# Will this change to a Trainium2 kernel pass its check?

The kernel runs 3 model parts in a row (siglip, confl, internlm) on the 8 cores of one Trainium2 chip. It is written with Tile and Bass and kept as a source tree under src/, which a build step joins into one file. The check builds it, runs it in the instruction-level simulator with the race detector on, and compares the outputs with a reference. The source before the change passes.

## The change

~~~diff
--- a/src/schedule.py
+++ b/src/schedule.py
@@ -17,43 +17,42 @@
     sg_attn.attention(e)
     sg_proj.residual_in(e)
     sg_ffn.prepare(e)
-    keep_warm(e, 6, 18)
+    keep_warm(e, 6, 4)
     e.stream.after(e.sg.mixr)
     cache.load_keys(e, range(0, 8))
     sg_proj.project(e)
     cf_load.vectors(e)
     il_load.vectors(e)
-    cf_load.rotary(e)
     e.stream.after(e.sg.hall1)
     cf_load.weights_qkv(e)
     cache.load_values(e, range(0, 2))
-    cache.load_keys(e, range(8, 10))
+    cache.load_keys(e, range(8, 11))
     cf_load.diagonals(e, range(0, 1))
-    keep_warm(e, 7, 1)
+    keep_warm(e, 7, 4)
     sg_ffn.up(e)
     cf_load.diagonals(e, range(1, 2))
     sg_ffn.down(e)
     cf_ffn.prepare(e, "f1", e.cf.f1up, 6)
-    keep_warm(e, 6, 5)
+    keep_warm(e, 7, 6)
     sg_ffn.total(e)
 def confl(e):
     cf_ffn.norm_first(e)
     cf_load.diagonals(e, range(2, 5))
-    cache.turn_keys(e, range(0, 5), by_act=True)
-    keep_warm(e, 5, 4)
+    cache.turn_keys(e, range(0, 4), by_act=True)
+    keep_warm(e, 5, 2)
     e.stream.after(e.cf.hall1)
     cf_load.weights_out(e)
     il_load.angles(e)
     cf_ffn.first(e)
     cf_qkv.prepare(e)
+    cf_load.rotary(e)
     cf_load.diagonals(e, range(5, 7))
-    cache.turn_keys(e, range(5, 8), by_act=True)
+    cache.turn_keys(e, range(4, 6), by_act=True)
     cf_ffn.total(e)
     cf_qkv.normed(e)
     cf_qkv.halo(e)
-    cache.turn_keys(e, range(8, 10), by_act=True)
+    cache.turn_keys(e, range(6, 11), by_act=True)
     cf_load.diagonals(e, range(7, 8))
-    keep_warm(e, 5, 4)
     e.stream.after(e.cf.hall1)
     cf_load.weights_pw1(e, 0)
     cf_load.weights_pw1(e, 1)
@@ -67,7 +66,7 @@
     sg_ffn.send(e)
     cf_proj.project(e)
     e.stream.after(e.cf.mixr)
-    cache.load_keys(e, range(10, 16))
+    cache.load_keys(e, range(11, 16))
     cf_load.weights_ffn2(e)
     sg_ffn.store(e)
     cf_qkv.release(e)
@@ -77,14 +76,14 @@
     conv.taps(e)
     conv.finish(e)
     cf_ffn.norm_second(e)
-    cache.turn_keys(e, range(10, 16))
+    cache.turn_keys(e, range(11, 16))
     il_qkv.merge(e, range(0, 5))
-    keep_warm(e, 5, 4)
+    keep_warm(e, 5, 2)
+    e.stream.after(e.cf.hall1)
+    cache.load_values(e, range(2, 3))
     last.ahead(e)
     il_qkv.merge(e, range(5, 8))
     last.ahead_down(e)
-    e.stream.after(e.cf.recvz)
-    cache.load_values(e, range(2, 3))
     last.others(e)
     last.norm_ahead(e)
     last.others_end(e)
~~~

## Review

The change moves cf_load.rotary, key loads and turns, the values load of range 2 to 3, and several keep_warm counts. What does src/schedule.py show as the order of calls around these places?

~~~text
$ cat -n src/schedule.py | sed -n '1,80p'
1	from src.common import consts
2	from src.common.order import keep_warm
3	from src.confl import attn as cf_attn, conv, ffn as cf_ffn, last, load as cf_load, out as cf_out, proj as cf_proj, qkv as cf_qkv
4	from src.internlm import attn as il_attn, cache, load as il_load, out as il_out, qkv as il_qkv
5	from src.siglip import attn as sg_attn, ffn as sg_ffn, load as sg_load, proj as sg_proj, qkv as sg_qkv
6	def siglip(e):
7	    sg_load.first(e)
8	    e.pid_dve = e.nc.vector.partition_id()
9	    keep_warm(e, 5, 12)
10	    sg_qkv.head(e)
11	    e.pid_pool = e.nc.gpsimd.partition_id()
12	    sg_load.weights(e)
13	    cf_load.weights_ffn1(e)
14	    cf_load.rows(e)
15	    il_load.rows(e)
16	    consts.edges(e)
17	    sg_attn.attention(e)
18	    sg_proj.residual_in(e)
19	    sg_ffn.prepare(e)
20	    keep_warm(e, 6, 18)
21	    e.stream.after(e.sg.mixr)
22	    cache.load_keys(e, range(0, 8))
23	    sg_proj.project(e)
24	    cf_load.vectors(e)
25	    il_load.vectors(e)
26	    cf_load.rotary(e)
27	    e.stream.after(e.sg.hall1)
28	    cf_load.weights_qkv(e)
29	    cache.load_values(e, range(0, 2))
30	    cache.load_keys(e, range(8, 10))
31	    cf_load.diagonals(e, range(0, 1))
32	    keep_warm(e, 7, 1)
33	    sg_ffn.up(e)
34	    cf_load.diagonals(e, range(1, 2))
35	    sg_ffn.down(e)
36	    cf_ffn.prepare(e, "f1", e.cf.f1up, 6)
37	    keep_warm(e, 6, 5)
38	    sg_ffn.total(e)
39	def confl(e):
40	    cf_ffn.norm_first(e)
41	    cf_load.diagonals(e, range(2, 5))
42	    cache.turn_keys(e, range(0, 5), by_act=True)
43	    keep_warm(e, 5, 4)
44	    e.stream.after(e.cf.hall1)
45	    cf_load.weights_out(e)
46	    il_load.angles(e)
47	    cf_ffn.first(e)
48	    cf_qkv.prepare(e)
49	    cf_load.diagonals(e, range(5, 7))
50	    cache.turn_keys(e, range(5, 8), by_act=True)
51	    cf_ffn.total(e)
52	    cf_qkv.normed(e)
53	    cf_qkv.halo(e)
54	    cache.turn_keys(e, range(8, 10), by_act=True)
55	    cf_load.diagonals(e, range(7, 8))
56	    keep_warm(e, 5, 4)
57	    e.stream.after(e.cf.hall1)
58	    cf_load.weights_pw1(e, 0)
59	    cf_load.weights_pw1(e, 1)
60	    cf_load.weights_pw2(e)
61	    cf_qkv.qkv(e)
62	    arrived = cf_attn.attention(e)
63	    cf_proj.window(e)
64	    sg_ffn.turned(e)
65	    keep_warm(e, 5, 6)
66	    arrived(hold=True)
67	    sg_ffn.send(e)
68	    cf_proj.project(e)
69	    e.stream.after(e.cf.mixr)
70	    cache.load_keys(e, range(10, 16))
71	    cf_load.weights_ffn2(e)
72	    sg_ffn.store(e)
73	    cf_qkv.release(e)
74	    conv.gate(e)
75	    il_load.weights_qkv(e)
76	    cf_ffn.prepare(e, "f2", e.cf.f2up, 0)
77	    conv.taps(e)
78	    conv.finish(e)
79	    cf_ffn.norm_second(e)
80	    cache.turn_keys(e, range(10, 16))
~~~

src/schedule.py gives the full order of calls from line 6 to line 80: rotary at line 26 precedes cf_load.weights_qkv, and turn_keys runs in four pieces. What do load_keys, load_values and turn_keys in the cache file do, and on which engines?

~~~text
$ cat -n src/internlm/cache.py | sed -n '1,80p'
1	from src.common.order import aps, banks, sems
2	CHUNKS, RUN = 16, 8
3	def load_keys(e, chunks):
4	    past = e.ins["internlm_k_past"].rearrange("b o s e -> (b o s) e")
5	    for c in chunks:
6	        e.stream.whole((e.il.KT[c], past[c * 1024 : c * 1024 + 1024, :].rearrange("(p j) e -> p j e", j=RUN)))
7	def turn_keys(e, chunks, by_act=False):
8	    nc, A = e.nc, e.A
9	    pe, dv, ac = sems(e, "pe", "dv", "ac")
10	    for c in chunks:
11	        kt, bank = e.il.KT[c], 6 + c % 2
12	        on_act = by_act or c % 2
13	        who = ac if on_act else dv
14	        with e.tc.tile_critical(done={(pe, 1): aps(e.c.ident_b) + banks(e, bank), (who, 1): [kt[:], *banks(e, bank)]}):
15	            ps = A.bf(bank, 8, 128)
16	            for j in range(RUN):
17	                op = nc.tensor.transpose(ps[:, j, :], kt[:, j, :], e.c.ident_b[:])
18	            op.then_inc(pe, 1)
19	            dst = kt[:].rearrange("p b (j a) -> p j b a", j=RUN)
20	            src = ps.rearrange("p j (b a) -> p j b a", b=8)
21	            if on_act:
22	                nc.scalar.wait_ge(pe, 1)
23	                nc.scalar.copy(dst, src).then_inc(ac, 1)
24	            else:
25	                nc.vector.wait_ge(pe, 1)
26	                nc.vector.tensor_copy(dst, src).then_inc(dv, 1)
27	def load_values(e, chunks):
28	    past = e.ins["internlm_v_past"].rearrange("b o s e -> s (b o) e")
29	    e.stream.whole(*[(e.il.V[c], past[:, c * 32 : c * 32 + 32, :]) for c in chunks])
~~~

The load and turn code: load_keys and load_values pass through e.stream, and turn_keys uses PSUM bank 6 plus c modulo 2 inside tile_critical, copying in place over il.KT. Which files does src hold, where stream, sems, banks and the tile placements are likely defined?

~~~text
$ wc -l src/*
     1 src/NAME
   206 src/build.py
    48 src/common/arena.py
   108 src/common/attn.py
    43 src/common/consts.py
    53 src/common/exchange.py
    92 src/common/ffn.py
    23 src/common/fold.py
    99 src/common/norm.py
    45 src/common/order.py
    70 src/common/proj.py
    25 src/common/stream.py
    35 src/confl/attn.py
    13 src/confl/config.py
    70 src/confl/conv.py
    38 src/confl/ffn.py
   237 src/confl/last.py
    60 src/confl/load.py
     9 src/confl/out.py
    84 src/confl/plan.py
    19 src/confl/proj.py
    63 src/confl/qkv.py
    78 src/internlm/attn.py
    29 src/internlm/cache.py
     6 src/internlm/config.py
    14 src/internlm/load.py
    28 src/internlm/out.py
    33 src/internlm/plan.py
    75 src/internlm/qkv.py
    37 src/main.py
   109 src/schedule.py
    51 src/siglip/attn.py
     7 src/siglip/config.py
    27 src/siglip/ffn.py
    23 src/siglip/load.py
    64 src/siglip/norm_in.py
    42 src/siglip/plan.py
    14 src/siglip/proj.py
    57 src/siglip/qkv.py
  2135 total
~~~

The file src/common/order.py is imported at line 1 of src/internlm/cache.py and line 2 of src/schedule.py. What do keep_warm, sems, banks and aps do there, in particular which bank does keep_warm take?

~~~text
$ cat -n src/common/order.py | sed -n '1,80p'
1	from concourse import mybir
2	AF = mybir.ActivationFunctionType
3	SEMS = {
4	    "pe": "PE", "ss": "PE scores", "tt": "PE turned", "pv": "PE mixes", "fp": "PE fill",
5	    "dv": "DVE", "mx": "DVE maxima", "ev": "DVE evacuations", "mo": "DVE mixes",
6	    "ac": "ACT", "pp": "ACT exponentials", "ea": "ACT evacuations", "fe": "ACT fill",
7	    "po": "Pool",
8	}
9	def allocate(tc):
10	    return {n: tc.alloc_semaphore(n) for n in SEMS}
11	def sems(e, *names):
12	    return [e.sem[n] for n in names]
13	class Count:
14	    def __init__(self, sem):
15	        self.sem, self.n = sem, 0
16	    def __call__(self, op):
17	        op.then_inc(self.sem, 1)
18	        self.n += 1
19	        return self.n
20	    def at(self, n=None):
21	        return (self.sem, self.n if n is None else n)
22	    def behind(self, engine):
23	        engine.wait_ge(self.sem, self.n)
24	        return self(engine.nop())
25	def counts(e, *names):
26	    return [Count(e.sem[n]) for n in names]
27	def table(e, func):
28	    return e.nc.scalar.activation(e.c.scrap[:, 1:2], e.c.scrap[:, 0:1], func)
29	def busy(e, bank, n):
30	    ones = e.c.ones_b
31	    for _ in range(n):
32	        op = e.nc.tensor.matmul(e.A.f32(bank, 512), lhsT=ones[:], rhs=ones[:, 0:1].to_broadcast([128, 512]), start=True, stop=True)
33	    return op
34	def keep_warm(e, bank, n, ahead=()):
35	    pe = e.sem["pe"]
36	    with e.tc.tile_critical(done={(pe, 1): [e.c.ones_b[:], *aps(*ahead), *banks(e, bank)]}):
37	        for w in ahead:
38	            op = e.nc.tensor.matmul(e.A.f32(bank, 512), lhsT=e.c.ones_b[:], rhs=w[:], start=True, stop=True)
39	        if n:
40	            op = busy(e, bank, n)
41	        op.then_inc(pe, 1)
42	def aps(*tensors):
43	    return [t[:] for t in tensors]
44	def banks(e, *numbers):
45	    return [e.A.bank[b][:] for b in numbers]
~~~

keep_warm writes the named bank by matmuls and lists it in the critical done table; the file list names plan files. How does src/confl/plan.py place the tiles of rotary, vectors, diagonals and f1up in SBUF?

~~~text
$ cat -n src/confl/plan.py | sed -n '1,80p'
1	from src.common.arena import ACT, BF, CONST, F32, MID, W_A, W_B, W_C
2	from src.confl.config import K, W, WW
3	PLAN = {
4	    "rows": (MID + 8448, [128, 128], BF),
5	    "rows2": (CONST + 768, [128, 128], BF),
6	    "rows3": (MID + 8704, [128, 128], BF),
7	    "cst": (MID + 8960, [128, 2, 4, 32], BF),
8	    "rep": (MID + 9472, [128, 2, 4, 128], BF),
9	    "cols": (CONST + 2432, [128, 128], F32),
10	    "cols2": (CONST + 2944, [128, 36], F32),
11	    "b16": (CONST + 5664, [128, 128], BF),
12	    "taps": (CONST + 3104, [128, 120], F32),
13	    "cos": (CONST + 3584, [128, 512], BF),
14	    "sin": (CONST + 4608, [128, 512], BF),
15	    "f1up": (W_B, [128, K, 512], BF),
16	    "f1down": (W_B + 8192, [128, 4, 1024], BF),
17	    "wqkv": (W_C, [128, K, 384], BF),
18	    "wo": (W_C + 6144, [128, K, 1024], BF),
19	    "pw1a": (W_A + 16384, [128, 4, 2048], BF),
20	    "pw1b": (W_A + 32768, [128, 4, 2048], BF),
21	    "pw2": (W_B, [128, K, 1024], BF),
22	    "f2up": (W_C, [128, K, 512], BF),
23	    "f2down": (W_C + 8192, [128, 4, 1024], BF),
24	    **{f"diag{k}": (MID + 3840 * k, [128, 15, 128], BF) for k in range(8)},
25	    "xf": (ACT, [128, K, W], F32),
26	    "xb": (ACT + 2048, [128, K, W], F32),
27	    "cen": (ACT + 4096, [128, K, WW], F32),
28	    "sq": (ACT + 6592, [128, K, WW], BF),
29	    "h0": (ACT + 7840, [128, 4, W], BF),
30	    "h1": (ACT + 8352, [128, 4, W], BF),
31	    "hall0": (ACT + 9216, [128, 8, 4 * W], BF),
32	    "hall1": (ACT + 13312, [128, 8, 4 * W], BF),
33	    **{f"hid{m}": (ACT + 22528 + 1024 * m, [128, 512], BF) for m in range(4)},
34	    "rall": (ACT + 18432, [128, 8, W], F32),
35	    "xm": (ACT + 50432, [128, K, W], BF),
36	    "cb": (ACT + 51456, [128, K, W], BF),
37	    **{f"send{i}": (ACT + 27648 + 3072 * i, [128, 8, 192 if i < 2 else 128], BF) for i in range(3)},
38	    **{f"recv{i}": (ACT + 36864 + 3072 * i, [128, 8, 192 if i < 2 else 128], BF) for i in range(3)},
39	    "hs": (ACT + 20480, [128, K, 14], F32),
40	    "halo": (ACT + 22528, [128, 10, K, 14], F32),
41	    "qraw": (ACT + 27648, [128, 2, 512], BF),
42	    "k": (ACT + 29696, [128, 512], BF),
43	    "q0": (ACT + 30720, [128, 512], BF),
44	    "q1": (ACT + 48416, [128, 512], BF),
45	    "t1": (ACT + 31744, [128, 2, 512], BF),
46	    "t2": (ACT + 36864, [128, 2, 512], BF),
47	    "v": (ACT + 40960, [128, 4, 2, 65], BF),
48	    "P": (ACT + 9216, [128, 5, 512], BF),
49	    "small": (ACT + 20928, [128, 64], F32),
50	    "PT": (ACT + 31744, [128, 2, 4, 526], BF),
51	    "mixs": (ACT + 42016, [78, 8, 128], BF),
52	    "vT": (ACT + 44064, [128, 512], BF),
53	    "mixr": (ACT + 45088, [78, 8, 128], BF),
54	    "mixT": (ACT + 21184, [128, K, WW], BF),
55	    "xw": (ACT + 31744, [128, K, WW], F32),
56	    "xa": (ACT + 34240, [128, K, WW], F32),
57	    "sig": (ACT + 36736, [128, K, WW], F32),
58	    "u": (ACT + 39232, [128, K, WW], BF),
59	    "cv": (ACT + 27648, [128, K, W], F32),
60	    "hn0": (ACT + 29696, [128, 4, W], BF),
61	    "hn1": (ACT + 30208, [128, 4, W], BF),
62	    "us": (ACT + 40480, [128, K, W], BF),
63	    "xaw": (ACT + 22528, [128, K, WW], BF),
64	    "cbw": (ACT + 23776, [128, K, WW], BF),
65	    "hw0": (ACT + 25024, [128, 4, WW], BF),
66	    "hw1": (ACT + 25664, [128, 4, WW], BF),
67	    "recvx": (W_B, [128, 8, 64], F32),
68	    "recvz": (W_B + 2048, [128, 8, 128], BF),
69	    "xs": (MID + 2048, [128, 8, 64], F32),
70	    "sendz": (MID + 4096, [128, 8, 128], BF),
71	    **{f"hidz{m}": (MID + 6144 + 256 * m, [128, 128], BF) for m in range(4)},
72	    "xz": (MID + 7168, [128, K, 16], F32),
73	    "cenz": (MID + 7680, [128, K, 16], F32),
74	    "cgz": (MID + 29696, [128, K, 16], F32),
75	    "sqz": (MID + 30208, [128, K, 16], BF),
76	    "yz": (MID + 30464, [128, K, 16], BF),
77	    "xmz": (ACT + 46080, [128, K, 16], BF),
78	    "xbz": (ACT + 46336, [128, K, 16], F32),
79	    "yT": (ACT + 25600, [128, K, W], BF),
80	    "yn": (ACT + 48224, [128, 512], BF),
~~~

The placement of il.KT and il.V decides which older tiles the loads may overwrite. Which offsets does src/internlm/plan.py give them?

~~~text
$ cat -n src/internlm/plan.py | sed -n '1,33p'
1	from src.common.arena import BF, CONST, F32, KT, MID, W_A, W_B, W_C
2	OLD = W_A + 32768
3	PLAN = {
4	    "rows": (MID + 11520, [128, 128], BF),
5	    "cols": (CONST + 5952, [128, 16], F32),
6	    "cos": (CONST + 1824, [128, 64], BF),
7	    "sin": (CONST + 1952, [128, 64], BF),
8	    "wqkv": (OLD, [128, 16, 512], BF),
9	    "wo": (W_C + 16384, [128, 16, 256], BF),
10	    **{f"KT{c}": (KT + 2048 * c, [128, 8, 128], BF) for c in range(16)},
11	    **{f"V{c}": (W_A + 8192 * c, [128, 32, 128], BF) for c in range(4)},
12	    "z": (MID + 2048, [128, 8, 128], BF),
13	    "sq": (MID + 4096, [128, 8, 128], BF),
14	    "rowsz": (MID + 6144, [128, 1024], BF),
15	    "mall": (OLD, [128, 8, 256], BF),
16	    "qr": (OLD + 4096, [128, 3, 128], F32),
17	    "t1": (OLD + 5632, [128, 3, 128], F32),
18	    "t2": (OLD + 7168, [128, 3, 128], F32),
19	    "small": (OLD + 8704, [128, 128], F32),
20	    "vb": (OLD + 9216, [128, 128], BF),
21	    "qT": (OLD + 9472, [128, 2, 128], BF),
22	    "st": (OLD + 9984, [128, 2, 128], F32),
23	    "pf": (OLD + 11008, [128, 2, 128], F32),
24	    "pb": (OLD + 12032, [128, 2, 128], BF),
25	    "PT": (OLD + 12544, [128, 2, 128], BF),
26	    "pdiag": (OLD + 13056, [128, 2, 128], BF),
27	    "mixT": (OLD + 13568, [128, 256], BF),
28	    "y2": (OLD + 14080, [128, 256], BF),
29	    "yall": (W_B + 4096, [128, 8, 256], BF),
30	    **{f"w{k}": (W_B + 8192 + 1024 * k, [128, 512], BF) for k in range(8)},
31	    "tmp": (MID + 25600, [128, 2, 512], F32),
32	}
33	ARRIVALS = ("mall", "yall")
~~~

The moved call cf_load.rotary is defined in src/confl/load.py. Which tiles and engines do rotary, vectors, weights and diagonals use there?

~~~text
$ cat -n src/confl/load.py | sed -n '1,60p'
1	from concourse import mybir
2	from src.common import consts
3	from src.common.order import aps, banks, sems
4	from src.common.stream import blocks
5	from src.confl.config import COL2, SCALE, TAPS, VEC, VEC2
6	OP = mybir.AluOpType
7	def rows(e):
8	    s, i = e.cf, e.ins
9	    e.stream.rows(s.rows, [(i["confl_" + n][:], 8, 128) for n in VEC])
10	    e.nc.gpsimd.memset(s.rows2[:], 0.0)
11	    e.stream.rows(s.rows2, [(i["confl_" + n][:], r, 128) for n, r in VEC2])
12	    e.stream.load(s.rows3, [(s.rows3[0:120, :], i["confl_taps"].rearrange("j (k p) -> (j k) p", p=128))])
13	    e.stream.load(s.cst, [(s.cst[:, n, :, :], i["confl_" + c].rearrange("(t p) f -> p t f", p=128)) for n, c in enumerate(("cos", "sin"))])
14	def vectors(e):
15	    nc, s = e.nc, e.cf
16	    consts.columns(e, 7, s.cols, s.rows, 128)
17	    consts.columns(e, 6, s.cols2, s.rows2, 34)
18	    consts.columns(e, 7, s.taps, s.rows3, 120)
19	    nc.vector.tensor_copy(s.b16[:], s.cols[:])
20	    b_q = s.cols2[:, COL2["b_q"] : COL2["b_q"] + 1]
21	    nc.vector.tensor_scalar(b_q, b_q, SCALE, None, op0=OP.mult)
22	def rotary(e):
23	    nc, s, A = e.nc, e.cf, e.A
24	    pe, dv, po = sems(e, "pe", "dv", "po")
25	    done = {(po, 2): aps(s.cst, s.rep), (pe, 2): aps(s.rep, e.c.ident_b) + banks(e, 6, 7), (dv, 2): aps(s.cos, s.sin) + banks(e, 6, 7)}
26	    with e.tc.tile_critical(done=done):
27	        for n, dst in enumerate((s.cos, s.sin)):
28	            for t in range(4):
29	                rep = s.rep[:, n, t, :].rearrange("p (q f) -> p q f", q=4)
30	                op = nc.gpsimd.tensor_copy(rep, s.cst[:, n, t, :].unsqueeze(1).to_broadcast([128, 4, 32]))
31	            op.then_inc(po, 1)
32	            nc.tensor.wait_ge(po, n + 1)
33	            for t in range(4):
34	                op = nc.tensor.transpose(A.bf(6 + n, 4, 128)[:, t, :], s.rep[:, n, t, :], e.c.ident_b[:])
35	            op.then_inc(pe, 1)
36	            nc.vector.wait_ge(pe, n + 1)
37	            nc.vector.tensor_copy(dst[:], A.bf(6 + n, 512)).then_inc(dv, 1)
38	def diagonals(e, blocks):
39	    nc, s, dv = e.nc, e.cf, e.sem["dv"]
40	    with e.tc.tile_critical(done={(dv, 1): aps(*[s.diag[k] for k in blocks], s.taps, e.c.ident_b)}):
41	        for k in blocks:
42	            for j in range(TAPS):
43	                op = nc.vector.tensor_scalar(s.diag[k][:, j, :], e.c.ident_b[:], s.taps[:, 8 * j + k : 8 * j + k + 1], None, op0=OP.mult)
44	        op.then_inc(dv, 1)
45	def weights_ffn1(e):
46	    s, i = e.cf, e.ins
47	    e.stream.whole((s.f1up, blocks(i["confl_w_f1up"])), (s.f1down, blocks(i["confl_w_f1down"])))
48	def weights_qkv(e):
49	    s, i = e.cf, e.ins
50	    e.stream.load(s.wqkv, [(s.wqkv[:, :, j * 128 : (j + 1) * 128], blocks(i["confl_w_" + n])) for j, n in enumerate("qkv")])
51	def weights_out(e):
52	    e.stream.whole((e.cf.wo, blocks(e.ins["confl_w_o"])))
53	def weights_pw1(e, half):
54	    w = (e.cf.pw1a, e.cf.pw1b)[half]
55	    e.stream.whole((w, blocks(e.ins["confl_w_pw1"])[:, 4 * half : 4 * half + 4, :]))
56	def weights_pw2(e):
57	    e.stream.whole((e.cf.pw2, blocks(e.ins["confl_w_pw2"])))
58	def weights_ffn2(e):
59	    s, i = e.cf, e.ins
60	    e.stream.whole((s.f2up, blocks(i["confl_w_f2up"])), (s.f2down, blocks(i["confl_w_f2down"])))
~~~

Plan and load lines showed cst at MID+8960 (512 bytes) and rep at MID+9472 (2048 bytes) inside diag2, MID+7680 to MID+11520; after the change diagonals(2,5) writes diag2 before rotary reads cst. Open hazards: this overlap, banks 6 and 7, V2, waits. Which lib code decides reads of a tensor whose bytes another tensor overwrote?

~~~text
$ grep -rnE 'another tensor|uninit|unwritten|stale|not owned|last writer|last_writer|clobber|overwritten' lib/concourse
(library or docs, not printed)
~~~

rotary now follows cf_qkv.prepare and precedes cf_qkv.qkv. Where does src/confl/qkv.py use banks 6 and 7 and the cos and sin tiles?

~~~text
$ cat -n src/confl/qkv.py | sed -n '1,63p'
1	from concourse import mybir
2	from src.common import fold, norm
3	from src.common.order import aps, banks, busy, sems
4	from src.confl.config import COL, COL2, K, PAD, SCALE, W
5	from src.confl.ffn import vec
6	OP, AF = mybir.AluOpType, mybir.ActivationFunctionType
7	def halo(e):
8	    nc, s = e.nc, e.cf
9	    nc.gpsimd.tensor_copy(s.hs[:, :, 0:PAD], s.xf[:, :, 0:PAD])
10	    nc.gpsimd.tensor_copy(s.hs[:, :, PAD : 2 * PAD], s.xf[:, :, W - PAD : W])
11	    nc.gpsimd.memset(s.halo[:, 0, :, :], 0.0)
12	    nc.gpsimd.memset(s.halo[:, 9, :, :], 0.0)
13	    e.X.gather(s.halo[:, 1:9, :, :].rearrange("p r k t -> p r (k t)"), s.hs[:].rearrange("p k t -> p (k t)"))
14	def prepare(e):
15	    s, c = e.cf, COL["b_a"]
16	    q, k, v = (s.cols2[:, COL2[n] : COL2[n] + 1] for n in ("b_q", "b_k", "b_vln"))
17	    spans = [(0, 128, q, SCALE, q), (128, 128, k, 1.0, k), (256, 128, v, 1.0, None)]
18	    fold.fold(e, s.wqkv, K, spans, vec(s, "g_a"), s.b16[:, c : c + 8], 5, {"b16": s.b16, "cols": [s.cols, s.cols2]})
19	def normed(e):
20	    s = e.cf
21	    norm.center(e, s.xf, s.xm, K, W, 1, s.h, s.sq[:, :, 0:W], [1, 2], {"x": [s.xf, s.xm], "sq": s.sq}, AF.Exp, 5)
22	    e.X.centred(s.hall, s.rall, s.h, e.c.rs[:, 0:W])()
23	    e.nc.gpsimd.memset(s.q0[64:128, :], 0.0)
24	    e.nc.gpsimd.memset(s.q1[0:64, :], 0.0)
25	def qkv(e):
26	    nc, s, A = e.nc, e.cf, e.A
27	    pe, dv, ac = sems(e, "pe", "dv", "ac")
28	    order = ((1, "b_k", 1.0, s.qraw[:, 1, :]), (0, "b_q", SCALE, s.qraw[:, 0, :]), (2, "b_vln", 1.0, s.vT[:]))
29	    done = {
30	        (pe, 5): aps(s.wqkv, s.hall0, s.hall1, e.c.rotT, s.qraw) + banks(e, 3, 4, 5, 6, 7), (pe, 6): aps(e.c.ones_b) + banks(e, 2), (ac, 3): aps(s.qraw, s.vT, s.cols2) + banks(e, 3, 4, 5),
31	        (dv, 5): aps(s.k), (dv, 8): aps(s.q0), (dv, 9): aps(s.q1), (dv, 10): aps(s.rall, s.qraw, s.t1, s.t2, s.cos, s.sin) + banks(e, 3, 4, 5, 6, 7),
32	    }
33	    with e.tc.tile_critical(done=done):
34	        for half, hall in enumerate(s.hall):
35	            for n, (i, _, _, _) in enumerate(order):
36	                for k in range(4):
37	                    lhsT = s.wqkv[:, 4 * half + k, i * 128 : (i + 1) * 128]
38	                    op = nc.tensor.matmul(A.f32(3 + n, 8, 64), lhsT=lhsT, rhs=hall[:, :, k * 64 : (k + 1) * 64], start=half + k == 0, stop=half * k == 3)
39	                if half:
40	                    op.then_inc(pe, 1)
41	        def scaled(n, count):
42	            i, b, scale, out = order[n]
43	            nc.vector.wait_ge(pe, n + 1)
44	            nc.vector.tensor_tensor(A.f32(3 + n, 8, 64), A.f32(3 + n, 8, 64), s.rall[:], OP.mult).then_inc(dv, 1)
45	            nc.scalar.wait_ge(dv, count)
46	            nc.scalar.activation(out, A.f32(3 + n, 512), AF.Identity, bias=s.cols2[:, COL2[b] : COL2[b] + 1], scale=scale).then_inc(ac, 1)
47	        scaled(0, 1)
48	        scaled(1, 2)
49	        for n in range(2):
50	            i = 1 - n
51	            nc.tensor.wait_ge(ac, n + 1)
52	            nc.tensor.matmul(A.f32(6 + n, 512), lhsT=e.c.rotT[:], rhs=s.qraw[:, i, :], start=True, stop=True).then_inc(pe, 1)
53	            nc.vector.wait_ge(ac, n + 1)
54	            nc.vector.tensor_tensor(s.t1[:, i, :], s.qraw[:, i, :], s.cos[:], OP.mult).then_inc(dv, 1)
55	            nc.vector.wait_ge(pe, 4 + n)
56	            nc.vector.tensor_tensor(s.t2[:, i, :], A.f32(6 + n, 512), s.sin[:], OP.mult).then_inc(dv, 1)
57	            nc.vector.wait_ge(dv, 3 * n + 4)
58	            for rows, out in ((slice(0, 64), s.q0), (slice(64, 128), s.q1)) if n else ((slice(0, 128), s.k),):
59	                nc.vector.tensor_tensor(out[rows, :], s.t1[rows, i, :], s.t2[rows, i, :], OP.add).then_inc(dv, 1)
60	        scaled(2, 10)
61	        busy(e, 2, 7).then_inc(pe, 1)
62	def release(e):
63	    e.X.grant("hall", e.cf.hall0, e.cf.hall1, e.cf.rall)
~~~

Banks 6 and 7 in qkv are listed in its done table. Line 176 of lib/concourse/timeline_sim.py names check_uninitialized_reads. Which lines in lib raise the error for reads that belong to another tensor?

~~~text
$ grep -rnE 'check_uninitialized_reads|[Uu]ninitialized (read|memory)|belongs to|was (released|freed)|overlap.kill|reused by|dead tensor|now holds' lib/concourse
(library or docs, not printed)
~~~

The grep pointed to lib/concourse/bass_interp_rust.pyi lines 453 to 465, where a read of bytes of another tensor raises by default. What exactly do lines 450 to 470 say of scope and default?

~~~text
$ cat -n lib/concourse/bass_interp_rust.pyi | sed -n '448,472p'
(library or docs, not printed)
~~~

Beside the overlap, the wait on e.cf.recvz becomes one on e.cf.hall1 before the load of V2. V2 at W_A+16384 lies on pw1a. src/confl/conv.py lists its critical sections, so which section reads pw1a, and is it listed and placed ahead of the moved load?

~~~text
$ cat -n src/confl/conv.py | sed -n '1,70p'
1	from concourse import mybir
2	from src.common import norm, proj
3	from src.common.order import aps, banks, sems, table
4	from src.confl.config import K, PAD, TAPS, W, WW
5	from src.confl.ffn import vec
6	OP, AF = mybir.AluOpType, mybir.ActivationFunctionType
7	class Wide:
8	    def __init__(self, s):
9	        self.cen, self.cb, self.sq = s.cen, s.cbw, s.sq
10	def gate(e):
11	    nc, s, A = e.nc, e.cf, e.A
12	    used = {"x": [s.xa, s.xaw], "out": [[s.hw0], [s.hw1]], "cols": [s.cols]}
13	    norm.ln_columns(e, s.xa, s.xaw, K, WW, vec(s, "g_c"), vec(s, "b_c"), 1, s.hw, Wide(s), [4, 5], used, AF.Sigmoid, spare=6)
14	    pe, dv, ac = sems(e, "pe", "dv", "ac")
15	    done = {
16	        (pe, 4): aps(s.pw1a, s.pw1b, s.hw0, s.hw1, s.rows2, e.c.ident_b) + banks(e, 0, 1, 2, 3), (ac, 2): aps(s.sig) + banks(e, 0, 2),
17	        (dv, 4): aps(s.sig, s.u, e.c.edge) + banks(e, 1, 3),
18	    }
19	    with e.tc.tile_critical(done=done):
20	        for g in range(2):
21	            for half in range(2):
22	                for i in (1, 0):
23	                    ps = A.f32(2 * g + 1 - i, 4, WW)
24	                    for j in range(4):
25	                        m = 8 * i + 4 * g + j
26	                        for k in range(4):
27	                            lhsT = (s.pw1a, s.pw1b)[half][:, k, m * 128 : (m + 1) * 128]
28	                            nc.tensor.matmul(ps[:, j, :], lhsT=lhsT, rhs=s.hw[half][:, k, :], start=half + j + k == 0, stop=False, skip_group_check=True)
29	                        if half:
30	                            pick = e.c.ident_b[:, m : m + 1].to_broadcast([128, WW])
31	                            op = nc.tensor.matmul(ps[:, j, :], lhsT=s.rows2[:], rhs=pick, start=False, stop=True, skip_group_check=True)
32	                    if half:
33	                        op.then_inc(pe, 1)
34	            sig = s.sig[:, 4 * g : 4 * g + 4, :]
35	            nc.scalar.wait_ge(pe, 2 * g + 1)
36	            nc.scalar.activation(sig, A.f32(2 * g, 4, WW), AF.Sigmoid).then_inc(ac, 1)
37	            nc.vector.wait_ge(ac, g + 1)
38	            nc.vector.wait_ge(pe, 2 * g + 2)
39	            nc.vector.tensor_tensor(s.u[:, 4 * g : 4 * g + 4, :], A.f32(2 * g + 1, 4, WW), sig, OP.mult).then_inc(dv, 1)
40	        nc.vector.wait_ge(dv, 2)
41	        for i, cols in enumerate((slice(0, PAD), slice(PAD + W, WW))):
42	            nc.vector.tensor_scalar(s.u[:, :, cols], s.u[:, :, cols], e.c.edge[:, i : i + 1], None, op0=OP.mult).then_inc(dv, 1)
43	def taps(e):
44	    nc, s, A = e.nc, e.cf, e.A
45	    pe, dv, ac = sems(e, "pe", "dv", "ac")
46	    done = {
47	        (pe, 2): aps(*s.diag, s.u) + banks(e, 6, 7), (ac, 1): aps(e.c.scrap), (ac, 3): aps(s.xm) + banks(e, 6, 7), (dv, 2): aps(s.cv) + banks(e, 6, 7),
48	    }
49	    with e.tc.tile_critical(done=done):
50	        table(e, AF.Sqrt).then_inc(ac, 1)
51	        for g in range(2):
52	            ps = A.f32(6 + g, 4, W)
53	            for k in range(4 * g, 4 * g + 4):
54	                for j in range(TAPS):
55	                    op = nc.tensor.matmul(ps[:, k - 4 * g, :], lhsT=s.diag[k][:, j, :], rhs=s.u[:, k, j : j + W], start=j == 0, stop=j == TAPS - 1)
56	            op.then_inc(pe, 1)
57	            half = slice(4 * g, 4 * g + 4)
58	            nc.scalar.wait_ge(pe, g + 1)
59	            nc.scalar.copy(s.xm[:, half, :], ps).then_inc(ac, 1)
60	            nc.vector.wait_ge(ac, g + 2)
61	            nc.vector.tensor_copy(s.cv[:, half, :], ps).then_inc(dv, 1)
62	def finish(e):
63	    nc, s = e.nc, e.cf
64	    nc.gpsimd.tensor_tensor(s.xb[:], s.xa[:, :, PAD : PAD + W], norm.spread(vec(s, "b_pw2"), W), OP.add)
65	    used = {"x": [s.cv, s.xm], "out": [[s.hn0], [s.hn1]], "cols": [s.cols]}
66	    norm.ln_columns(e, s.cv, s.xm, K, W, vec(s, "g_dw"), vec(s, "b_dw"), 1, s.hn, s, [4, 5], used, AF.Silu, spare=6, dve_only=True)
67	    for i, hn in enumerate(s.hn):
68	        nc.scalar.activation(s.us[:, 4 * i : 4 * i + 4, :], hn[:], AF.Silu)
69	    used = {"src": [s.us], "x": [s.xb], "cols": [], "out": [s.xf], "copy": [s.xm]}
70	    proj.project(e, K, W, s.pw2, s.xb, s.xf, s.xm, [2, 3], used, src=s.us)
~~~

lib/concourse/bass_interp_rust.pyi lines 461 to 463 describe a property, True by default, under which reading unwritten bytes or those of another tensor raises; runs that do not test data values have it switched off. src/confl/conv.py line 28 reads pw1a before the V2 load; both sections list their tensors. The sync queue at V2 was not fully followed. Does the rotary read of cst fail after diagonals(2,5)?

## Verdict

1. The change moves cf_load.rotary from line 26 of src/schedule.py to after cf_qkv.prepare, which is behind cf_load.diagonals(e, range(2, 5)) at line 41. It also shifts key turns, fills and the V2 load.
2. src/confl/plan.py: cst lies at MID+8960 with 2*4*32*2 = 512 bytes, to MID+9472. rep runs from there with 2048 bytes, to MID+11520. diag2 starts at MID+3840*2 = MID+7680 with 15*128*2 = 3840 bytes, to MID+11520, so it covers both.
3. Before, rotary read cst (load.py line 30) ahead of the diag2 write (line 43). Now diag2 is written first, so the order is the wrong one.
4. The Pool copy at line 30 reads cst bytes last written through diag2. bass_interp_rust.pyi lines 461 to 463 make such a read raise by default. This risk weighs most and likely fires.
5. Banks 6 and 7: rotary, turn_keys, keep_warm and qkv list their banks in done.
6. V2 at W_A+16384 shares bytes with pw1a; conv.py lists pw1a at pe 4 (line 16), in a call ahead of the load.
7. The hall1 wait in place of recvz stays open with low weight. It comes later than the rotary read.

Forecast: bad read.

## The check

~~~text
tile_stack_siglip_confl_internlm.py: 37 modules, 1966 lines
E   concourse.bass_interp.WorkerFailure: Worker process crashed during simulation: 1 (exit code 1), 2 (exit code 1), 3 (exit code 1), 4 (exit code 1), 5 (exit code 1), 6 (exit code 1), 7 (exit code 1), 8 (exit code 1)
E   Worker 1 raised RuntimeError: Attempt to read data for sbuf tensor timed_kernel/cf_cst_158 (id: 71) accessed memory that's potentially conflicting with
E     - timed_kernel/cf_diag2_177 (debug: Some(OpDebugInfo(OpDebugInfoData { op_name: None, tensorizer_id: None, filename: Some("tile_stack_siglip_confl_internlm.py"), lineno: Some(30), bass_funcname: Some("common_arena__Arena.place"), kernel_name: Some("test_tile_stack_siglip_confl_internlm:timed_kernel"), 
E    [len(self.mem_ids) = 216]
E   caused by RuntimeError: in instruction I-1904: OpDebugInfo(OpDebugInfoData { op_name: None, tensorizer_id: None, filename: Some("tile_stack_siglip_confl_internlm.py"), lineno: Some(1173), bass_funcname: Some("confl_load__rotary"), kernel_name: Some("test_tile_stack_siglip_confl_internlm:timed_kernel"), 
E   (The other workers' errors are in this exception's `raised`, and on stderr.)
1 failed
~~~

## Finding the cause

The run confirmed a read of cf_cst conflicting with cf_diag2, in confl_load__rotary. Does src/common/consts.py place a tile on cst, rep, cos or sin?

~~~text
$ cat -n src/common/consts.py | sed -n '1,43p'
1	import numpy as np
2	from concourse import bass, mybir
3	from src.common.arena import BF, F32, CONST
4	OP = mybir.AluOpType
5	PLAN = {
6	    "ident_b": (CONST + 0, [128, 128], BF),
7	    "ident_f": (CONST + 256, [128, 128], F32),
8	    "ones_f": (CONST + 768, [128, 128], F32),
9	    "ones_b": (CONST + 1280, [128, 128], BF),
10	    "edge": (CONST + 1536, [128, 2], F32),
11	    "rotT": (CONST + 1568, [128, 128], BF),
12	    "rs": (CONST + 2112, [128, 80], F32),
13	    "mhalf": (CONST + 5632, [128, 4], F32),
14	    "eps": (CONST + 6048, [128, 2], F32),
15	    "scrap": (CONST + 6080, [128, 2], F32),
16	}
17	def build(e):
18	    nc, c = e.nc, e.c
19	    nc.gpsimd.memset(c.mhalf[:], -0.5)
20	    nc.gpsimd.memset(c.ones_f[:], 1.0)
21	    nc.gpsimd.affine_select(
22	        c.ident_f[:], c.ones_f[:], pattern=[[-1, 128]], compare_op=OP.is_equal, fill=0.0, base=0, channel_multiplier=1
23	    )
24	    nc.gpsimd.tensor_copy(c.ident_b[:], c.ident_f[:])
25	    nc.gpsimd.memset(c.ones_b[:], 1.0)
26	    nc.gpsimd.memset(c.eps[:, 0:1], 1e-6)
27	    nc.gpsimd.memset(c.eps[:, 1:2], 1e-5)
28	    nc.gpsimd.memset(c.scrap[:], 1.0)
29	    for h in (0, 64):
30	        lo, hi = slice(h, h + 32), slice(h + 32, h + 64)
31	        nc.gpsimd.tensor_scalar(c.rotT[:, lo], c.ident_f[:, hi], -1.0, None, op0=OP.mult)
32	        nc.gpsimd.tensor_copy(c.rotT[:, hi], c.ident_f[:, lo])
33	def edges(e):
34	    table = np.ones((8, 2), np.float32)
35	    table[0, 0] = table[7, 1] = 0.0
36	    e.stream.whole((e.c.edge, e.nc.inline_tensor(table, name="edges")[bass.ds(e.pid_pool, 1), :].to_broadcast([128, 2])), queue="gpsimd")
37	def columns(e, bank, cols, rows, n):
38	    nc, ps = e.nc, e.A.bf(bank, n)
39	    pe, dv = e.sem["pe"], e.sem["dv"]
40	    with e.tc.tile_critical(done={(pe, 1): [rows[:], e.c.ident_b[:], e.A.bank[bank][:]], (dv, 1): [cols[:], e.A.bank[bank][:]]}):
41	        nc.tensor.transpose(ps, rows[0:n, :], e.c.ident_b[0:n, 0:n]).then_inc(pe, 1)
42	        nc.vector.wait_ge(pe, 1)
43	        nc.vector.tensor_copy(cols[:, 0:n], ps).then_inc(dv, 1)
~~~

Where do norm_first, diagonals(2,5) and rotary stand in the changed src/schedule.py, so that rotary can be placed ahead of diag2?

~~~text
$ cat -n src/schedule.py | sed -n '17,92p'
17	    sg_attn.attention(e)
18	    sg_proj.residual_in(e)
19	    sg_ffn.prepare(e)
20	    keep_warm(e, 6, 4)
21	    e.stream.after(e.sg.mixr)
22	    cache.load_keys(e, range(0, 8))
23	    sg_proj.project(e)
24	    cf_load.vectors(e)
25	    il_load.vectors(e)
26	    e.stream.after(e.sg.hall1)
27	    cf_load.weights_qkv(e)
28	    cache.load_values(e, range(0, 2))
29	    cache.load_keys(e, range(8, 11))
30	    cf_load.diagonals(e, range(0, 1))
31	    keep_warm(e, 7, 4)
32	    sg_ffn.up(e)
33	    cf_load.diagonals(e, range(1, 2))
34	    sg_ffn.down(e)
35	    cf_ffn.prepare(e, "f1", e.cf.f1up, 6)
36	    keep_warm(e, 7, 6)
37	    sg_ffn.total(e)
38	def confl(e):
39	    cf_ffn.norm_first(e)
40	    cf_load.diagonals(e, range(2, 5))
41	    cache.turn_keys(e, range(0, 4), by_act=True)
42	    keep_warm(e, 5, 2)
43	    e.stream.after(e.cf.hall1)
44	    cf_load.weights_out(e)
45	    il_load.angles(e)
46	    cf_ffn.first(e)
47	    cf_qkv.prepare(e)
48	    cf_load.rotary(e)
49	    cf_load.diagonals(e, range(5, 7))
50	    cache.turn_keys(e, range(4, 6), by_act=True)
51	    cf_ffn.total(e)
52	    cf_qkv.normed(e)
53	    cf_qkv.halo(e)
54	    cache.turn_keys(e, range(6, 11), by_act=True)
55	    cf_load.diagonals(e, range(7, 8))
56	    e.stream.after(e.cf.hall1)
57	    cf_load.weights_pw1(e, 0)
58	    cf_load.weights_pw1(e, 1)
59	    cf_load.weights_pw2(e)
60	    cf_qkv.qkv(e)
61	    arrived = cf_attn.attention(e)
62	    cf_proj.window(e)
63	    sg_ffn.turned(e)
64	    keep_warm(e, 5, 6)
65	    arrived(hold=True)
66	    sg_ffn.send(e)
67	    cf_proj.project(e)
68	    e.stream.after(e.cf.mixr)
69	    cache.load_keys(e, range(11, 16))
70	    cf_load.weights_ffn2(e)
71	    sg_ffn.store(e)
72	    cf_qkv.release(e)
73	    conv.gate(e)
74	    il_load.weights_qkv(e)
75	    cf_ffn.prepare(e, "f2", e.cf.f2up, 0)
76	    conv.taps(e)
77	    conv.finish(e)
78	    cf_ffn.norm_second(e)
79	    cache.turn_keys(e, range(11, 16))
80	    il_qkv.merge(e, range(0, 5))
81	    keep_warm(e, 5, 2)
82	    e.stream.after(e.cf.hall1)
83	    cache.load_values(e, range(2, 3))
84	    last.ahead(e)
85	    il_qkv.merge(e, range(5, 8))
86	    last.ahead_down(e)
87	    last.others(e)
88	    last.norm_ahead(e)
89	    last.others_end(e)
90	    e.stream.after(e.cf.recv2)
91	    cache.load_values(e, range(3, 4))
92	    il_load.weights_out(e)
~~~

src/common/consts.py places its tiles in CONST, none of them on cos or sin at CONST+3584 to CONST+5632 or in MID. src/schedule.py shows rotary at line 48 and diagonals(2,5) at line 40. Does the kernel pass with rotary between norm_first and that write?

The message names a read of cf_cst whose bytes conflict with cf_diag2, in rotary, the Pool copy at line 30 of src/confl/load.py. In src/confl/plan.py cst lies at MID+8960 to MID+9472 and rep at MID+9472 to MID+11520, both inside diag2 at MID+7680 to MID+11520. The change moved cf_load.rotary from line 26 of the old src/schedule.py, ahead of the Conformer, to line 48 of the new one, behind cf_load.diagonals(e, range(2, 5)) at line 40. So diag2 was written first and rotary read its bytes as cst. The cure is to run rotary behind norm_first at line 39 but ahead of line 40, which still keeps it out of the Siglip phase.

~~~diff
--- a/src/schedule.py
+++ b/src/schedule.py
@@ -37,6 +37,7 @@
     sg_ffn.total(e)
 def confl(e):
     cf_ffn.norm_first(e)
+    cf_load.rotary(e)
     cf_load.diagonals(e, range(2, 5))
     cache.turn_keys(e, range(0, 4), by_act=True)
     keep_warm(e, 5, 2)
@@ -45,7 +46,6 @@
     il_load.angles(e)
     cf_ffn.first(e)
     cf_qkv.prepare(e)
-    cf_load.rotary(e)
     cf_load.diagonals(e, range(5, 7))
     cache.turn_keys(e, range(4, 6), by_act=True)
     cf_ffn.total(e)
~~~

The check likely passes: rotary reads cst and uses rep while diag0 and diag1, which end at MID+7680, are the diagonals written so far, and diag2 is written after it. The remaining doubt is the earlier V2 load behind hall1, whose later neighbours in src/confl/last.py were not all read.

~~~text
tile_stack_siglip_confl_internlm.py: 37 modules, 1966 lines
Relative error of output 0 in the simulator: 3.684e-03
Relative error of output 1 in the simulator: 5.353e-03
Relative error of output 2 in the simulator: 6.357e-03
1 passed
~~~

The fix was run again with one part left out at a time (lines of the changed kernel):
- src/schedule.py:40: needed; without it: E   concourse.bass_interp.WorkerFailure: Worker process crashed during simulation: 2 (exit code 1), 3 (exit code 1), 4 (exit code 1), 5 (exit code 1), 6 (exit code 1), 7 (exit code 1), 8 (exit code 1)
- src/schedule.py:48: needed; without it: E   concourse.bass_interp.WorkerFailure: Worker process crashed during simulation: 1 (exit code 1), 2 (exit code 1), 3 (exit code 1), 4 (exit code 1), 5 (exit code 1), 6 (exit code 1), 7 (exit code 1)

## Why

In src/confl/plan.py, cst (MID+8960 to MID+9472) lies inside diag2 (MID+7680 to MID+11520). The change placed cf_load.rotary behind cf_load.diagonals(e, range(2, 5)) in src/schedule.py, so line 43 of src/confl/load.py wrote diag2 before the Pool copy at line 30 read cst. The run of the changed kernel stopped in confl_load__rotary with a read of cf_cst potentially conflicting with cf_diag2. With rotary moved between cf_ffn.norm_first and that diagonals call, and the rest of the change kept, the check passed.

In these runs, the kernel failed with rotary called after the diagonals call that writes diag2 over cst, and passed, in the fixed version, with rotary called before it.

Read before the verdict: src/schedule.py:1-80, src/internlm/cache.py:1-80, src/common/order.py:1-80, src/confl/plan.py:1-80, src/internlm/plan.py:1-33, src/confl/load.py:1-60, src/confl/qkv.py:1-63, lib/concourse/bass_interp_rust.pyi:448-472, src/confl/conv.py:1-70.
